# Will this change to a Trainium2 kernel pass its check?

The kernel runs 3 model parts in a row (w2v, aftf, olmo1) on the 8 cores of one Trainium2 chip. It is written with Tile and Bass and kept as a source tree under src/, which a build step joins into one file. The check builds it, runs it in the instruction-level simulator with the race detector on, and compares the outputs with a reference. The source before the change passes.

## The change

~~~diff
--- a/src/common/arena.py
+++ b/src/common/arena.py
@@ -17,7 +17,7 @@
         check(plan)
         base = nc.lookup_mloc(slab).addr
         self.t = {n: nc.alloc_sbuf_tensor_at(n, list(s), t, offset=base + o) for n, (o, s, t, _, _) in plan.items()}
-        for name, shape in (("y0_root", [1280, 1024]), ("y1_root", [512, 1024]), ("y2_root0", [256, 1024]), ("y2_root1", [256, 1024])):
+        for name, shape in (("y0_root", [1280, 1024]), ("y1_root0", [256, 1024]), ("y1_root1", [256, 1024]), ("y2_root0", [256, 1024]), ("y2_root1", [256, 1024])):
             self.t[name] = nc.dram_tensor(name, shape, BF16)
         self.pair = [nc.alloc_psum_tensor(f"pair{i}", [128, 2, 512], F32) for i in range(PAIRS)]
     def __getitem__(self, name):
--- a/src/schedule.py
+++ b/src/schedule.py
@@ -88,8 +88,8 @@
             gather(K, p.hd, p.h)
         mlp.run(K, B, (3,), (0, 1))
         fold = olmo1_fold.Fold(K, 1)
-        olmo1_fold.steps(K, fold, 8)
-    with exchange.round_of(K, 6, "p2_0_d0", "p2_0_d1", "z3_d", "pB_d0", "pB_d1", "y0_root"):
+        olmo1_fold.steps(K, fold, 6)
+    with exchange.round_of(K, 7, "p2_0_d0", "p2_0_d1", "z3_d", "pB_d0", "pB_d1", "y0_root", "y1_root0"):
         mlp.run(K, C, range(4), range(4), loads=olmo1_load.gate_up(K, "gate10", "gate11"))
         scatter(K, "p2_0_d0", "p2_0_s0")
         mlp.run(K, C, downs=range(4, 8))
@@ -97,6 +97,7 @@
         mlp.run(K, B, downs=(2, 3, 4), beside=fold, every=2)
         finish.run(K, C, ("stg2", 2))
         stores.send_stripes(K, a["y0_root"], w2v.A.stripes, a["yA"])
+        stores.send_rows(K, a["y1_root0"], a["y2"][0:32, :])
         olmo1_enter.run(K, a["y2"])
         mlp.run(K, B, downs=(5, 6))
         olmo1_enter.columns(K)
@@ -109,13 +110,13 @@
         z3()
         scatter(K, "pB_d0", "pB_s0")
         scatter(K, "pB_d1", "pB_s1")
-    names = ("p2_1_d0", "p2_1_d1", "p3_d0", "p3_d1", "y0_root", "y1_root", "y2_root0", "y2_root1")
+    names = ("p2_1_d0", "p2_1_d1", "p3_d0", "p3_d1", "y0_root", "y1_root1", "y2_root0", "y2_root1")
     with exchange.round_of(K, 8, *names):
         gateup.quarter(K, 0, olmo1_load.down(K, "dn00", "dn01"))
         for q in range(1, 4):
             gateup.quarter(K, q)
         load_(K, "olmo1_3", olmo1_load.down(K, "dn10", "dn11"))
-        stores.store(K, *stores.stripe_moves(K, a["y0_root"], w2v.A.stripes))
+        stores.store(K, *stores.stripe_moves(K, a["y0_root"], w2v.A.stripes), (K.outs[1][0:256, :], a["y1_root0"][:, :]))
         mlp.run(K, D, downs=range(8))
         scatter(K, "p2_1_d0", "p2_1_s0")
         scatter(K, "p2_1_d1", "p2_1_s1")
@@ -129,10 +130,11 @@
         down.total(K, 0)
         stores.send_rows(K, a["y2_root0"], a["y3"][:, 0:1024])
         finish.run(K, D)
-        stores.send_stripes(K, a["y1_root"], ((0, 1), (256, 1)), a["y2"])
+        stores.send_rows(K, a["y1_root1"], a["y2"][32:64, :])
         down.total(K, 1)
         stores.send_rows(K, a["y2_root1"], a["y3"][:, 1024:2048])
-    stores.store(K, (K.outs[2][:, 0:1024], a["y2_root0"][:, :]), *((K.outs[1][:, c : c + 512], a["y1_root"][:, c : c + 512]) for c in (0, 512)))
+    stores.store(K, (K.outs[2][:, 0:1024], a["y2_root0"][:, :]))
+    stores.store(K, (K.outs[1][256:512, :], a["y1_root1"][:, :]))
     stores.store(K, (K.outs[2][:, 1024:2048], a["y2_root1"][:, :]))
 def gather(K, dst, src, later=False):
     return exchange.gather(K, K.A[dst][:, :, :], K.A[src][:, :, :], later)
~~~

## Review

The diff splits y1_root into y1_root0 and y1_root1, cuts a step argument from 8 to 6 in src/schedule.py and changes a round count from 6 to 7. This look at the second half of src/schedule.py asks in what order the fold, the finish of C, the two sends and the later round stand.

~~~text
$ cat -n src/schedule.py | sed -n '60,139p'
60	        mlp.run(K, A, downs=range(4, 8))
61	        pA = scatter(K, "pA_d1", "pA_s1", later=True)
62	        attend.steps(K, both, 5)
63	        olmo1_fold.steps(K, fold, 5)
64	        pA()
65	        scatter(K, "mixB_d", "mixB_s")
66	        aftf_load.cast(K)
67	    with exchange.round_of(K, 5, "x1_d", "hB_d", "mix2_d", "h2_d0", "h2_d1"):
68	        finish.run(K, A, ("stg2", 0))
69	        enter.run(K, a["yA"])
70	        project.matmuls(K, B)
71	        project.columns(K, aftf_groups.ENTER)
72	        x1 = gather(K, "x1_d", "x1_s", later=True)
73	        project.norm(K, B)
74	        project.columns(K, B)
75	        x1()
76	        gather(K, "hB_d", "hB_s")
77	        near.flip(K)
78	        olmo1_fold.steps(K, fold)
79	        warm.run(K, 12)
80	        mix.run(K, aftf_load.late(K) + olmo1_load.gate_up(K, "up11"))
81	        scatter(K, "mix2_d", "mix2_s")
82	        mlp.run(K, B, (0, 1))
83	        project.matmuls(K, P, olmo1_load.gate_up(K, "up10"))
84	        project.norm(K, P)
85	        mlp.run(K, B, (2,))
86	        for p in (C, D):
87	            project.columns(K, p)
88	            gather(K, p.hd, p.h)
89	        mlp.run(K, B, (3,), (0, 1))
90	        fold = olmo1_fold.Fold(K, 1)
91	        olmo1_fold.steps(K, fold, 8)
92	    with exchange.round_of(K, 6, "p2_0_d0", "p2_0_d1", "z3_d", "pB_d0", "pB_d1", "y0_root"):
93	        mlp.run(K, C, range(4), range(4), loads=olmo1_load.gate_up(K, "gate10", "gate11"))
94	        scatter(K, "p2_0_d0", "p2_0_s0")
95	        mlp.run(K, C, downs=range(4, 8))
96	        scatter(K, "p2_0_d1", "p2_0_s1")
97	        mlp.run(K, B, downs=(2, 3, 4), beside=fold, every=2)
98	        finish.run(K, C, ("stg2", 2))
99	        stores.send_stripes(K, a["y0_root"], w2v.A.stripes, a["yA"])
100	        olmo1_enter.run(K, a["y2"])
101	        mlp.run(K, B, downs=(5, 6))
102	        olmo1_enter.columns(K)
103	        z3 = gather(K, "z3_d", "z3_s", later=True)
104	        mlp.run(K, B, downs=(7,))
105	        mlp.run(K, D, range(4))
106	        down.residual(K)
107	        olmo1_fold.steps(K, fold)
108	        warm.run(K, 20)
109	        z3()
110	        scatter(K, "pB_d0", "pB_s0")
111	        scatter(K, "pB_d1", "pB_s1")
112	    names = ("p2_1_d0", "p2_1_d1", "p3_d0", "p3_d1", "y0_root", "y1_root", "y2_root0", "y2_root1")
113	    with exchange.round_of(K, 8, *names):
114	        gateup.quarter(K, 0, olmo1_load.down(K, "dn00", "dn01"))
115	        for q in range(1, 4):
116	            gateup.quarter(K, q)
117	        load_(K, "olmo1_3", olmo1_load.down(K, "dn10", "dn11"))
118	        stores.store(K, *stores.stripe_moves(K, a["y0_root"], w2v.A.stripes))
119	        mlp.run(K, D, downs=range(8))
120	        scatter(K, "p2_1_d0", "p2_1_s0")
121	        scatter(K, "p2_1_d1", "p2_1_s1")
122	        finish.run(K, B)
123	        stores.send_stripes(K, a["y0_root"], w2v.B.stripes, a["yB"])
124	        for c in range(4):
125	            down.part(K, c)
126	            if c % 2:
127	                scatter(K, f"p3_d{c // 2}", f"p3_s{c // 2}")
128	        stores.store(K, *stores.stripe_moves(K, a["y0_root"], w2v.B.stripes))
129	        down.total(K, 0)
130	        stores.send_rows(K, a["y2_root0"], a["y3"][:, 0:1024])
131	        finish.run(K, D)
132	        stores.send_stripes(K, a["y1_root"], ((0, 1), (256, 1)), a["y2"])
133	        down.total(K, 1)
134	        stores.send_rows(K, a["y2_root1"], a["y3"][:, 1024:2048])
135	    stores.store(K, (K.outs[2][:, 0:1024], a["y2_root0"][:, :]), *((K.outs[1][:, c : c + 512], a["y1_root"][:, c : c + 512]) for c in (0, 512)))
136	    stores.store(K, (K.outs[2][:, 1024:2048], a["y2_root1"][:, :]))
137	def gather(K, dst, src, later=False):
138	    return exchange.gather(K, K.A[dst][:, :, :], K.A[src][:, :, :], later)
139	def scatter(K, dst, src, later=False):
~~~

Lines 91, 97 and 107 drain one fold in three portions, and line 118 now stores y1_root0 in the middle of a round. This look asks where src/ defines the stores helpers, round_of, Fold and steps, and which lines touch y2, y1_root or K.outs.

~~~text
$ grep -rnE 'def (send_stripes|send_rows|stripe_moves|store|round_of|steps)\b|class Fold|y1_root|K\.outs|"y2"|y0_root|Fold\(|beside' src
src/olmo1/down.py:23:            step = nc.tensor.transpose(ps[:, 32 * n : 32 * n + 32], a["y2"][0:32, 128 * n : 128 * n + 128], a["ident"][0:32, 0:32])
src/olmo1/down.py:26:        s.last(s.pe, a["y2"], a["ident"])
src/olmo1/fold.py:3:class Fold:
src/olmo1/fold.py:27:def steps(K, fold, n=None):
src/schedule.py:55:        fold = olmo1_fold.Fold(K, 0)
src/schedule.py:90:        fold = olmo1_fold.Fold(K, 1)
src/schedule.py:92:    with exchange.round_of(K, 6, "p2_0_d0", "p2_0_d1", "z3_d", "pB_d0", "pB_d1", "y0_root"):
src/schedule.py:97:        mlp.run(K, B, downs=(2, 3, 4), beside=fold, every=2)
src/schedule.py:99:        stores.send_stripes(K, a["y0_root"], w2v.A.stripes, a["yA"])
src/schedule.py:100:        olmo1_enter.run(K, a["y2"])
src/schedule.py:112:    names = ("p2_1_d0", "p2_1_d1", "p3_d0", "p3_d1", "y0_root", "y1_root", "y2_root0", "y2_root1")
src/schedule.py:118:        stores.store(K, *stores.stripe_moves(K, a["y0_root"], w2v.A.stripes))
src/schedule.py:123:        stores.send_stripes(K, a["y0_root"], w2v.B.stripes, a["yB"])
src/schedule.py:128:        stores.store(K, *stores.stripe_moves(K, a["y0_root"], w2v.B.stripes))
src/schedule.py:132:        stores.send_stripes(K, a["y1_root"], ((0, 1), (256, 1)), a["y2"])
src/schedule.py:135:    stores.store(K, (K.outs[2][:, 0:1024], a["y2_root0"][:, :]), *((K.outs[1][:, c : c + 512], a["y1_root"][:, c : c + 512]) for c in (0, 512)))
src/schedule.py:136:    stores.store(K, (K.outs[2][:, 1024:2048], a["y2_root1"][:, :]))
src/common/arena.py:20:        for name, shape in (("y0_root", [1280, 1024]), ("y1_root", [512, 1024]), ("y2_root0", [256, 1024]), ("y2_root1", [256, 1024])):
src/common/mlp.py:47:def run(K, p, ups=(), downs=(), beside=None, loads=(), every=1):
src/common/mlp.py:51:        if beside:
src/common/mlp.py:52:            beside.into(s, (4,))
src/common/mlp.py:57:                if beside and banks.i % every == 0:
src/common/mlp.py:58:                    beside.step()
src/common/exchange.py:7:def round_of(K, transfers, *filled):
src/common/stores.py:3:def send_stripes(K, dst, stripes, src):
src/common/stores.py:7:def send_rows(K, dst, src):
src/common/stores.py:9:def store(K, *moves):
src/common/stores.py:13:def stripe_moves(K, src, stripes):
src/common/stores.py:14:    return [(rows(K.outs[0], first, step, 0, 256), rows(src, first, step, 0, 256)) for first, step in stripes]
src/aftf/groups.py:8:        wdn="wdn2", ps=f"p2_{h}_s", pd=f"p2_{h}_d", x="xC", y="y2",
src/aftf/plan.py:29:    "y2": (42 * KB, (64, 1024), BF16, 15, 17),
src/w2v/attend.py:96:def steps(K, attend, n):
~~~

The list places round_of in src/common/exchange.py line 7 and the stores helpers in src/common/stores.py lines 3 to 14. This look at exchange.py asks what the number given to round_of counts, who increments and waits for it, and what the filled names allow.

~~~text
$ cat -n src/common/exchange.py | sed -n '1,70p'
1	from contextlib import contextmanager
2	from concourse import mybir
3	from concourse.replica_groups import get_cc_xor_peer_info
4	from src.common.section import whole
5	from src.common.types import CORES, GROUPS
6	@contextmanager
7	def round_of(K, transfers, *filled):
8	    outs = [whole(K.A[n]) for n in filled]
9	    with K.tc.collective(replica_groups=GROUPS, shared_outs=outs, sems=transfers) as cc:
10	        K.round = (cc, iter(cc.sems))
11	        yield
12	        assert next(K.round[1], None) is None, "the round has transfers left"
13	def send(K, dst, src, later, **how):
14	    cc, sems = K.round
15	    arrived = next(sems)
16	    with K.nc.named_scope("send_" + src.tensor.name):
17	        inc = cc.remote_dma_broadcast_einops(dst, src, remote_sem=arrived, **how)
18	        if later:
19	            return lambda: cc.wait_inc(arrived, inc, acquire=[dst], block_collective=True)
20	        cc.wait_inc(arrived, inc, acquire=[dst])
21	def gather(K, dst, src, later=False):
22	    flat = src if len(src.shape) == 2 else src.rearrange("p k t -> p (k t)")
23	    return send(K, dst, flat, later, repeat="R p c -> S p R c")
24	def scatter(K, dst, src, later=False):
25	    return send(K, dst, src, later, rearrange="R p S c -> S p R c")
26	def to_root(K, dst, parts):
27	    cc, sems = K.round
28	    arrived = next(sems)
29	    for place, src in parts(0):
30	        K.nc.sync.dma_start(out=place, in_=src)
31	    for arm in K.tc.SwitchCoreId([mybir.EngineType.Pool], n=128):
32	        rank = arm.logical % CORES
33	        if rank:
34	            peer = get_cc_xor_peer_info(arm.logical, rank)
35	            for place, src in parts(rank):
36	                cc.remote_dma(place, src, remote_sem=arrived, pid=peer.peer_pid, routing_id=peer.peer_routing_id, dma_engine_mask=peer.peer_dma_mask)
37	        else:
38	            masks = [get_cc_xor_peer_info(arm.logical + r, r).peer_dma_mask for r in range(1, CORES)]
39	            cc.wait_entry_barrier(synchronizes=[whole(dst)])
40	            cc.wait_inc(arrived, len(parts(0)) * sum(m.bit_count() for m in masks), acquire=[whole(dst)])
~~~

The list gave src/common/stores.py lines 3 to 14 for the sends and the output stores. This look at that file asks how many transfers each send issues, on which queue the store stands and what it waits for.

~~~text
$ cat -n src/common/stores.py | sed -n '1,40p'
1	from src.common import exchange
2	from src.w2v.config import rows
3	def send_stripes(K, dst, stripes, src):
4	    def parts(rank):
5	        return [(rows(dst, first, step, 32 * rank, 32), src[32 * h : 32 * h + 32, :]) for h, (first, step) in enumerate(stripes)]
6	    exchange.to_root(K, dst, parts)
7	def send_rows(K, dst, src):
8	    exchange.to_root(K, dst, lambda rank: [(dst[32 * rank : 32 * rank + 32, :], src)])
9	def store(K, *moves):
10	    with K.tc.If(K.rank == 0):
11	        for dst, src in moves:
12	            K.nc.sync.dma_start(out=dst, in_=src)
13	def stripe_moves(K, src, stripes):
14	    return [(rows(K.outs[0], first, step, 0, 256), rows(src, first, step, 0, 256)) for first, step in stripes]
~~~

stores.py line 8 gives send_rows one part per rank, and exchange.py takes one semaphore per send, at line 15 for a gather or scatter and at line 28 for a send to the root; lines 94 to 111 of schedule.py with the added send make seven sends, and lines 120 to 134 make eight. The list gave src/olmo1/fold.py lines 3 and 27. Which tiles and how many steps does Fold hold, and when?

~~~text
$ cat -n src/olmo1/fold.py | sed -n '1,45p'
1	from src.common.section import section
2	from src.common.types import ALU
3	class Fold:
4	    def __init__(self, K, c):
5	        self.K, self.c, self.i, self.scaled, self.added = K, c, 0, [], []
6	        self.todo = [(w, k) for w in ("up", "gate") for k in range(8)]
7	    def into(self, s, _):
8	        self.s = s
9	    def step(self):
10	        if self.i < len(self.todo):
11	            self.scaled.append(self.scale(*self.todo[self.i]))
12	        if 0 < self.i <= len(self.todo):
13	            self.add(*self.todo[self.i - 1])
14	        self.i += 1
15	    def scale(self, w, k):
16	        s, a, nc = self.s, self.K.A, self.K.nc
17	        high, g, t = a[f"{w}{self.c}1"], a["vec3"], a[f"ft{self.c}{self.i % 3}"]
18	        s.last(s.dve, high, g, t)
19	        s.dve.wait(*self.added[-2:-1])
20	        return s.dve.tick(nc.vector.tensor_scalar(out=t[:, :], in0=high[:, k, :], scalar1=g[:, 8 + k : 9 + k], scalar2=None, op0=ALU.mult))
21	    def add(self, w, k):
22	        s, a, nc = self.s, self.K.A, self.K.nc
23	        low, g, t = a[f"{w}{self.c}0"], a["vec3"], a[f"ft{self.c}{(self.i - 1) % 3}"]
24	        s.dve.wait(self.scaled[self.i - 1])
25	        s.last(s.dve, low, g, t)
26	        self.added.append(s.dve.tick(nc.vector.scalar_tensor_tensor(out=low[:, k, :], in0=low[:, k, :], scalar=g[:, k : k + 1], in1=t[:, :], op0=ALU.mult, op1=ALU.add)))
27	def steps(K, fold, n=None):
28	    left = len(fold.todo) + 1 - fold.i
29	    n = left if n is None else min(n, left)
30	    if not n:
31	        return
32	    with section(K, f"fold{fold.c}{fold.i}") as s:
33	        fold.into(s, None)
34	        for _ in range(n):
35	            fold.step()
~~~

fold.py line 6 sets sixteen scale items and lines 10 to 14 run scale i with add i-1, through ft tiles, up11, up10, gate11, gate10 and vec3. With six steps, two moves later. Where does each plan place these tiles and their neighbours, with which bounds of life?

~~~text
$ grep -rnE '^ *f?"[A-Za-z0-9_{}]+": \(|for .* in .*(range|\()|KB,|def check' src
src/olmo1/down.py:6:        for half, (clock, copy) in enumerate(((s.dve, nc.vector.tensor_copy), (s.act, nc.scalar.copy))):
src/olmo1/down.py:8:            for n in range(2):
src/olmo1/down.py:10:                for j in range(8):
src/olmo1/down.py:22:        for n in range(8):
src/olmo1/down.py:34:        for r in range(8):
src/olmo1/down.py:38:        for n in range(8):
src/olmo1/gateup.py:8:        for j in range(2):
src/olmo1/gateup.py:10:            for i, w in enumerate(("gate", "up")):
src/olmo1/gateup.py:11:                for c in range(8):
src/olmo1/plan.py:7:    **{n: (o * KB, (128, 8, 512), BF16, *SPAN[n]) for n, o in AT.items()},
src/olmo1/plan.py:8:    **{n: (o * KB, (128, 2, 2048), BF16, since, 17) for n, (o, since) in DOWN.items()},
src/olmo1/plan.py:9:    **{f"ft0{i}": ((16 + i) * KB, (128, 512), BF16, 6, 8) for i in range(3)},
src/olmo1/plan.py:10:    **{f"ft1{i}": ((102 + i) * KB, (128, 512), BF16, 9, 15) for i in range(3)},
src/olmo1/plan.py:11:    "z3_s": (67 * KB, (128, 8, 32), BF16, 15, 16),
src/olmo1/plan.py:12:    "z3_d": (135 * KB, (128, 8, 256), BF16, 11, 16),
src/olmo1/plan.py:13:    **{f"hid3_s{q}": ((62 + q) * KB, (128, 2, 256), BF16, 16, 17) for q in range(4)},
src/olmo1/plan.py:14:    "sg0": (193 * KB, (128, 256), F32, 16, 16),
src/olmo1/plan.py:15:    "sg1": (194 * KB, (128, 256), F32, 16, 16),
src/olmo1/plan.py:16:    "y1T": (66 * KB, (128, 256), BF16, 15, 17),
src/olmo1/plan.py:17:    **{f"p3_s{h}": ((102, 114)[h] * KB, (128, 8, 256), BF16, 17, 17) for h in range(2)},
src/olmo1/plan.py:18:    **{f"p3_d{h}": ((127 + 4 * h) * KB, (128, 8, 256), BF16, 16, 17) for h in range(2)},
src/olmo1/plan.py:19:    **{f"y3T{h}": ((67 * KB + 512, 66 * KB + 512)[h], (128, 256), BF16, 17, 17) for h in range(2)},
src/olmo1/plan.py:20:    "y3": (121 * KB, (32, 2048), BF16, 17, 17),
src/olmo1/plan.py:21:    "vec3": (197 * KB + 320, (128, 16), F32, 0, 15),
src/olmo1/plan.py:22:    "vec3_b": (197 * KB + 384, (128, 16), BF16, 0, 5),
src/olmo1/fold.py:6:        self.todo = [(w, k) for w in ("up", "gate") for k in range(8)]
src/olmo1/fold.py:34:        for _ in range(n):
src/olmo1/enter.py:18:        for half, clock in enumerate((s.dve, s.act)):
src/olmo1/enter.py:20:            for k in range(4):
src/schedule.py:86:        for p in (C, D):
src/schedule.py:115:        for q in range(1, 4):
src/schedule.py:124:        for c in range(4):
src/schedule.py:135:    stores.store(K, (K.outs[2][:, 0:1024], a["y2_root0"][:, :]), *((K.outs[1][:, c : c + 512], a["y1_root"][:, c : c + 512]) for c in (0, 512)))
src/common/warm.py:5:        for _ in range(n):
src/common/section.py:21:        self.clocks = [Clock(self, getattr(nc, e), sem) for e, sem in zip(ENGINES, sems)]
src/common/section.py:29:        for (clock, _), t in self.at_end.items():
src/common/arena.py:9:def check(plan):
src/common/arena.py:10:    rows = [(o, o + width(s, t), a, b, n) for n, (o, s, t, a, b) in plan.items()]
src/common/arena.py:11:    for i, (lo, hi, a, b, n) in enumerate(rows):
src/common/arena.py:19:        self.t = {n: nc.alloc_sbuf_tensor_at(n, list(s), t, offset=base + o) for n, (o, s, t, _, _) in plan.items()}
(212 lines in all)
~~~

src/olmo1/plan.py lines 7 to 10 take the weight tiles from AT, SPAN and DOWN, put ft10 to ft12 at 102 to 104 KB with bounds 9 to 15; line 21 holds vec3 to 15. This read asks which tables place up11, gate11, up10 and the dn tiles, and from which bound on.

~~~text
$ cat -n src/olmo1/plan.py | sed -n '1,24p'
1	from src.common.types import BF16, F32
2	KB = 1024
3	AT = {"gate00": 0, "gate01": 8, "up00": 46, "up01": 54, "gate10": 16, "gate11": 54, "up10": 8, "up11": 54}
4	SPAN = {"gate00": (2, 15), "up00": (2, 15), "gate01": (2, 8), "up01": (2, 8), "gate10": (11, 16), "up10": (9, 16), "gate11": (13, 15), "up11": (9, 12)}
5	DOWN = {"dn00": (70, 13), "dn01": (78, 13), "dn10": (165, 16), "dn11": (26, 16)}
6	PLAN = {
7	    **{n: (o * KB, (128, 8, 512), BF16, *SPAN[n]) for n, o in AT.items()},
8	    **{n: (o * KB, (128, 2, 2048), BF16, since, 17) for n, (o, since) in DOWN.items()},
9	    **{f"ft0{i}": ((16 + i) * KB, (128, 512), BF16, 6, 8) for i in range(3)},
10	    **{f"ft1{i}": ((102 + i) * KB, (128, 512), BF16, 9, 15) for i in range(3)},
11	    "z3_s": (67 * KB, (128, 8, 32), BF16, 15, 16),
12	    "z3_d": (135 * KB, (128, 8, 256), BF16, 11, 16),
13	    **{f"hid3_s{q}": ((62 + q) * KB, (128, 2, 256), BF16, 16, 17) for q in range(4)},
14	    "sg0": (193 * KB, (128, 256), F32, 16, 16),
15	    "sg1": (194 * KB, (128, 256), F32, 16, 16),
16	    "y1T": (66 * KB, (128, 256), BF16, 15, 17),
17	    **{f"p3_s{h}": ((102, 114)[h] * KB, (128, 8, 256), BF16, 17, 17) for h in range(2)},
18	    **{f"p3_d{h}": ((127 + 4 * h) * KB, (128, 8, 256), BF16, 16, 17) for h in range(2)},
19	    **{f"y3T{h}": ((67 * KB + 512, 66 * KB + 512)[h], (128, 256), BF16, 17, 17) for h in range(2)},
20	    "y3": (121 * KB, (32, 2048), BF16, 17, 17),
21	    "vec3": (197 * KB + 320, (128, 16), F32, 0, 15),
22	    "vec3_b": (197 * KB + 384, (128, 16), BF16, 0, 5),
23	}
~~~

The plan tables are in lines 3 to 8 of src/olmo1/plan.py, just read. The first grep put the fold's interleaved steps in src/common/mlp.py lines 47 to 58. How many steps are taken there beside downs 2, 3 and 4 with every=2, and how do the loads stand to them?

~~~text
$ cat -n src/common/mlp.py | sed -n '1,80p'
1	from src.common.section import section
2	from src.common.types import ACTF
3	def chunks(T):
4	    n = 8 if 8 * T <= 512 else 4
5	    return [(r, n) for r in range(0, 8, n)]
6	class Banks:
7	    def __init__(self, K, s):
8	        self.K, self.s, self.i, self.emptied = K, s, 0, []
9	    def take(self, n):
10	        self.s.pe.wait(*self.emptied[-2:-1] if self.i > 1 else ())
11	        self.i += 1
12	        return self.K.A.bank(6 + (self.i - 1) % 2)[:, 0:n]
13	    def give(self, mark):
14	        self.emptied.append(mark)
15	        return mark
16	def up(K, s, p, banks, tiles):
17	    nc, a, T = K.nc, K.A, p.T
18	    h, w, hid = a[p.hd], a[p.wup], a[p.hid]
19	    for j in tiles:
20	        for r0, nr in chunks(T):
21	            ps = banks.take(nr * T)
22	            for k in range(8):
23	                cols = h[:, r0 : r0 + nr, T * k : T * k + T]
24	                mm = nc.tensor.matmul(ps, lhsT=w[:, k, 128 * j : 128 * j + 128], rhs=cols, start=k == 0, stop=k == 7)
25	            s.act.wait(s.pe.tick(mm))
26	            b, out = a[p.vec][:, p.bup + j : p.bup + j + 1], hid[:, j, r0 * T : r0 * T + nr * T]
27	            s.last(s.pe, h, w)
28	            s.last(s.act, hid, a[p.vec], a.pair[3])
29	            banks.give(s.act.tick(nc.scalar.activation(out=out, in_=ps, func=ACTF.Gelu_apprx_tanh, bias=b)))
30	            yield
31	def down(K, s, p, banks, tiles):
32	    nc, a, T = K.nc, K.A, p.T
33	    w, hid = a[p.wdn], a[p.hid]
34	    s.pe.wait(*banks.emptied[-1:])
35	    for j in tiles:
36	        for r0, nr in chunks(T):
37	            ps = banks.take(nr * T)
38	            for k in range(4):
39	                mm = nc.tensor.matmul(ps, lhsT=w[:, k, 128 * j : 128 * j + 128], rhs=hid[:, k, r0 * T : r0 * T + nr * T], start=k == 0, stop=k == 3)
40	            e, copy = ((s.dve, nc.vector.tensor_copy), (s.act, nc.scalar.copy))[banks.i % 2]
41	            e.wait(s.pe.tick(mm))
42	            out = a[f"{p.ps}{j // 4}"]
43	            s.last(s.pe, w, hid)
44	            s.last(e, out, a.pair[3])
45	            banks.give(e.tick(copy(out[:, r0 : r0 + nr, T * (j % 4) : T * (j % 4) + T], ps.rearrange("p (s t) -> p s t", t=T))))
46	            yield
47	def run(K, p, ups=(), downs=(), beside=None, loads=(), every=1):
48	    a = K.A
49	    with section(K, f"mlp_{p.hid}_{len(ups)}{len(downs)}") as s:
50	        banks = Banks(K, s)
51	        if beside:
52	            beside.into(s, (4,))
53	        for steps in (up(K, s, p, banks, ups), down(K, s, p, banks, downs)):
54	            for _ in steps:
55	                if banks.i == 1:
56	                    K.stream.put(K, s, loads, (s.pe, 1))
57	                if beside and banks.i % every == 0:
58	                    beside.step()
~~~

Plan line 3 puts up11 and gate11 both at 54 KB, and line 4 keeps up11 to 12 and gate11 from 13; mlp.py lines 55 to 58 put the loads at the first bank and take fold steps at even banks.i for B, whose chunk count was not shown. The grep showed src/common/section.py. How does a section track or release such tiles?

~~~text
$ cat -n src/common/section.py | sed -n '1,60p'
1	from contextlib import contextmanager
2	ENGINES = ("tensor", "scalar", "vector", "gpsimd")
3	def whole(t):
4	    return t[tuple(slice(None) for _ in t.shape)]
5	class Clock:
6	    def __init__(self, section, engine, sem):
7	        self.section, self.engine, self.sem, self.n, self.seen = section, engine, sem, 0, {}
8	    def tick(self, step):
9	        step.then_inc(self.sem, 1)
10	        self.n += 1
11	        return self, self.n
12	    def wait(self, *marks):
13	        for clock, n in marks:
14	            if clock.section is self.section and self.seen.get(clock, 0) < n:
15	                self.seen[clock] = n
16	                self.engine.wait_ge(clock.sem, n)
17	class Section:
18	    def __init__(self, nc, sems, done):
19	        self.done, self.at_end, self.loads = done, {}, {}
20	        self.sp = Clock(self, nc.sync, None)
21	        self.clocks = [Clock(self, getattr(nc, e), sem) for e, sem in zip(ENGINES, sems)]
22	        self.pe, self.act, self.dve, self.pool = self.clocks
23	    def free(self, mark, *tensors):
24	        self.done.setdefault((mark[0].sem, mark[1]), []).extend(map(whole, tensors))
25	    def last(self, clock, *tensors):
26	        for t in tensors:
27	            self.at_end[clock, t.name] = t
28	    def close(self):
29	        for (clock, _), t in self.at_end.items():
30	            self.free((clock, clock.n), t)
31	        for c in self.clocks:
32	            if c.n:
33	                self.done.setdefault((c.sem, c.n), [])
34	@contextmanager
35	def section(K, name):
36	    done = {}
37	    with K.nc.named_scope(name), K.tc.tile_critical(name=name, done=done):
38	        s = Section(K.nc, K.sems, done)
39	        yield s
40	        s.close()
~~~

Continuing from mlp.py line 56, the loads of gate10 and gate11 go through K.stream.put. This look asks where put is defined, how it orders a load after earlier readers, and how gate_up builds the move.

~~~text
$ grep -rnE 'def (put|gate_up|down|load_|last|wait|tick|whole)\b|class (Stream|Clock)|stream|dma_start' src
src/olmo1/gateup.py:18:                    K.stream.put(K, s, loads, full)
src/olmo1/load.py:6:def gate_up(K, *names):
src/olmo1/load.py:13:def down(K, *names):
src/schedule.py:25:    a, load_ = K.A, K.stream.issue
src/common/section.py:3:def whole(t):
src/common/section.py:5:class Clock:
src/common/section.py:8:    def tick(self, step):
src/common/section.py:12:    def wait(self, *marks):
src/common/section.py:25:    def last(self, clock, *tensors):
src/common/stream.py:3:class Stream:
src/common/stream.py:7:    def put(self, K, s, loads, *marks):
src/common/stream.py:15:            K.nc.sync.dma_start(out=dst, in_=src, allow_slow_non_contiguous=bool(slow)).then_inc(sem, 16)
src/common/mlp.py:31:def down(K, s, p, banks, tiles):
src/common/mlp.py:56:                    K.stream.put(K, s, loads, (s.pe, 1))
src/common/project.py:13:                    K.stream.put(K, s, loads, s.pe.tick(mm))
src/common/exchange.py:30:        K.nc.sync.dma_start(out=place, in_=src)
src/common/context.py:4:from src.common.stream import Stream
src/common/context.py:12:    stream: Any = None
src/common/context.py:16:        self.stream = Stream(self.tc)
src/common/stores.py:12:            K.nc.sync.dma_start(out=dst, in_=src)
src/aftf/mix.py:33:        K.stream.put(K, s, loads, full)
src/aftf/load.py:2:from src.common.stream import blocked, folded
src/w2v/load.py:2:from src.common.stream import blocked, folded
src/w2v/load.py:28:    nc.scalar.dma_start(out=s[:, BUP : BUP + 4], in_=i["w2v_b_up"][:].rearrange("(j p) -> p j", p=128), allow_slow_non_contiguous=True)
src/w2v/load.py:31:        K.nc.scalar.dma_start(out=K.A["vec1_b"][:, c : c + n], in_=K.ins["w2v_" + name][:].rearrange("(p k) -> p k", k=n))
src/w2v/load.py:36:    nc.scalar.dma_start(out=a["bo1"][:, :], in_=i["w2v_b_o"][:].unsqueeze(0).broadcast_to([96, 1024]))
src/w2v/load.py:37:    nc.scalar.dma_start(out=a["bd1"][:, :], in_=i["w2v_b_down"][:].unsqueeze(0).broadcast_to([96, 1024]))
src/w2v/qkv.py:17:        K.stream.put(K, s, loads, full)
~~~

section.py line 37 makes each section a tile_critical with a done table, lines 28 to 33 fill it from s.last, and stream.py line 15 issues the load on the sync queue. This read of src/common/stream.py asks what the gate10 and gate11 loads wait for and which reader may see them.

~~~text
$ cat -n src/common/stream.py | sed -n '1,40p'
1	from src.common.section import section, whole
2	RING = 8
3	class Stream:
4	    def __init__(self, tc):
5	        self.ring = [tc.alloc_semaphore(f"load{i}") for i in range(RING)]
6	        self.turn = 0
7	    def put(self, K, s, loads, *marks):
8	        s.sp.wait(*marks)
9	        for tensor, dst, src, *slow in loads:
10	            sem = self.ring[self.turn % RING]
11	            n = s.loads.get(sem.num, 0)
12	            if self.turn >= RING:
13	                K.nc.sync.wait_ge(sem, n)
14	            s.loads[sem.num] = n + 16
15	            K.nc.sync.dma_start(out=dst, in_=src, allow_slow_non_contiguous=bool(slow)).then_inc(sem, 16)
16	            s.done.setdefault((sem, n + 16), []).append(whole(tensor))
17	            self.turn += 1
18	    def issue(self, K, name, loads):
19	        with section(K, "load_" + name) as s:
20	            self.put(K, s, loads)
21	def folded(K, name, src, k=8):
22	    t = K.A[name]
23	    return t, whole(t), K.ins[src][:, :].rearrange("(p k) n -> p k n", k=k)
24	def blocked(K, name, src):
25	    t = K.A[name]
26	    return t, whole(t), K.ins[src][:, :].rearrange("(k p) n -> p k n", p=128)
~~~

The stream file's lines 3 to 15 carry the load. This grep asks whether the library tracks SBUF by bytes or by tensor name when up11 is read after gate11 was loaded in the same place, and where lib/concourse decides that.

~~~text
$ grep -rnE 'stale|another tensor|uninitiali[sz]ed|unwritten|owner.*(read|tensor)|overlap.*(tensor|byte|alias)' lib/concourse
(library or docs, not printed)
~~~

stream.py lines 8 to 16 show no fold mark among the load's explicit marks; the lib/concourse lines did not show whether a read of another tensor's bytes is caught, so that stays open. up11 slices 6 and 7 now follow the gate11 load into the same 54 KB place in source order. Does the check report that read, or only differing outputs?

## Verdict

1. The change splits y1_root in two, sends C's half in the round that opens at schedule.py line 92, whose count goes from 6 to 7 transfers, and shortens fold 1's first run from 8 to 6 steps.
2. Counts: schedule.py lines 94 to 111 plus the new send give seven transfers. The round at line 113 keeps eight: one send replaces one. exchange.py takes one semaphore per send, at line 15 for gathers and scatters and at line 28 for sends to the root. This closes the count hazard.
3. Rows: stores.py lines 3 to 8 give stripes 0 and 256 the halves 0:32 and 32:64 of y2, at 32*rank. The new sends and stores keep that map.
4. The y1_root0 store follows its round's wait in source order (exchange.py line 40). The library side of round exit was not read; this stays open at low weight.
5. The fold weighs most. fold.py lines 6 to 20 scale up11 slice i at step i. Eight steps read slices 0 to 7 before line 93 loads gate11. Six steps leave slices 6 and 7 for line 97.
6. olmo1/plan.py line 3 puts up11 and gate11 both at 54 KB; line 4 ends up11's declared life at 12 and starts gate11's at 13. mlp.py lines 55 and 56 issue the load at the first bank of C. Thus the scale of slices 6 and 7 reads gate11's bytes under up11's name. arena.check compares declared lives and likely cannot see it.
7. Tile likely orders the later read after the load, so a race is less likely. The simulator likely reports a bad read; if not, outputs would be wrong.

Forecast: bad read.

## The check

~~~text
tile_stack_w2v_aftf_olmo1.py: 37 modules, 1237 lines
E   concourse.bass_interp.WorkerFailure: Worker process crashed during simulation: 1 (exit code 1), 2 (exit code 1), 3 (exit code 1), 4 (exit code 1), 6 (exit code 1), 8 (exit code 1)
E   Worker 1 raised RuntimeError: Attempt to read data for sbuf tensor timed_kernel/up11_208 (id: 121) accessed memory that's potentially conflicting with
E     - timed_kernel/gate11_206 (debug: Some(OpDebugInfo(OpDebugInfoData { op_name: None, tensorizer_id: None, filename: Some("tile_stack_w2v_aftf_olmo1.py"), lineno: Some(395), bass_funcname: Some("common_arena__Arena.__init__"), kernel_name: Some("test_tile_stack_w2v_aftf_olmo1:timed_kernel"), 
E    [len(self.mem_ids) = 149]
E   caused by RuntimeError: in instruction I-2169: OpDebugInfo(OpDebugInfoData { op_name: None, tensorizer_id: None, filename: Some("tile_stack_w2v_aftf_olmo1.py"), lineno: Some(741), bass_funcname: Some("olmo1_fold__Fold.scale"), kernel_name: Some("test_tile_stack_w2v_aftf_olmo1:timed_kernel/mlp_hidB_03"), 
E   (The other workers' errors are in this exception's `raised`, and on stderr.)
1 failed
~~~

## Finding the cause

The message names a read of up11 in Fold.scale, scope mlp_hidB_03, at bytes that gate11 had written: the hazard weighed most came true. This grep from that scale call asks which calls take fold steps in the changed src/ and where gate11 and up11 are named.

~~~text
$ grep -rnE '_fold\.steps|beside=fold|gate11|up11|y1_root' src
src/olmo1/plan.py:3:AT = {"gate00": 0, "gate01": 8, "up00": 46, "up01": 54, "gate10": 16, "gate11": 54, "up10": 8, "up11": 54}
src/olmo1/plan.py:4:SPAN = {"gate00": (2, 15), "up00": (2, 15), "gate01": (2, 8), "up01": (2, 8), "gate10": (11, 16), "up10": (9, 16), "gate11": (13, 15), "up11": (9, 12)}
src/schedule.py:56:        olmo1_fold.steps(K, fold, 10)
src/schedule.py:63:        olmo1_fold.steps(K, fold, 5)
src/schedule.py:78:        olmo1_fold.steps(K, fold)
src/schedule.py:80:        mix.run(K, aftf_load.late(K) + olmo1_load.gate_up(K, "up11"))
src/schedule.py:91:        olmo1_fold.steps(K, fold, 6)
src/schedule.py:92:    with exchange.round_of(K, 7, "p2_0_d0", "p2_0_d1", "z3_d", "pB_d0", "pB_d1", "y0_root", "y1_root0"):
src/schedule.py:93:        mlp.run(K, C, range(4), range(4), loads=olmo1_load.gate_up(K, "gate10", "gate11"))
src/schedule.py:97:        mlp.run(K, B, downs=(2, 3, 4), beside=fold, every=2)
src/schedule.py:100:        stores.send_rows(K, a["y1_root0"], a["y2"][0:32, :])
src/schedule.py:108:        olmo1_fold.steps(K, fold)
src/schedule.py:113:    names = ("p2_1_d0", "p2_1_d1", "p3_d0", "p3_d1", "y0_root", "y1_root1", "y2_root0", "y2_root1")
src/schedule.py:119:        stores.store(K, *stores.stripe_moves(K, a["y0_root"], w2v.A.stripes), (K.outs[1][0:256, :], a["y1_root0"][:, :]))
src/schedule.py:133:        stores.send_rows(K, a["y1_root1"], a["y2"][32:64, :])
src/schedule.py:137:    stores.store(K, (K.outs[1][256:512, :], a["y1_root1"][:, :]))
src/common/arena.py:20:        for name, shape in (("y0_root", [1280, 1024]), ("y1_root0", [256, 1024]), ("y1_root1", [256, 1024]), ("y2_root0", [256, 1024]), ("y2_root1", [256, 1024])):
~~~

The previous lines concern the fold calls; this look at check.log asks which instruction and scope the failed workers name besides worker 1, and whether another tensor or another kind of failure appears there.

~~~text
$ grep -rnE 'raised|Attempt to read|conflict|uninitialized|in instruction|Race|waiting for' check.log
17:RuntimeError: in instruction I-2169: OpDebugInfo(OpDebugInfoData { op_name: None, tensorizer_id: None, filename: Some("tile_stack_w2v_aftf_olmo1.py"), lineno: Some(741), bass_funcname: Some("olmo1_fold__Fold.scale"), kernel_name: Some("test_tile_stack_w2v_aftf_olmo1:timed_kernel/ml
33:RuntimeError: Attempt to read data for sbuf tensor timed_kernel/up11_208 (id: 121) accessed memory that's potentially conflicting with
37:RuntimeError: in instruction I-2169: OpDebugInfo(OpDebugInfoData { op_name: None, tensorizer_id: None, filename: Some("tile_stack_w2v_aftf_olmo1.py"), lineno: Some(741), bass_funcname: Some("olmo1_fold__Fold.scale"), kernel_name: Some("test_tile_stack_w2v_aftf_olmo1:timed_kernel/ml
53:RuntimeError: Attempt to read data for sbuf tensor timed_kernel/up11_208 (id: 121) accessed memory that's potentially conflicting with
57:RuntimeError: in instruction I-2169: OpDebugInfo(OpDebugInfoData { op_name: None, tensorizer_id: None, filename: Some("tile_stack_w2v_aftf_olmo1.py"), lineno: Some(741), bass_funcname: Some("olmo1_fold__Fold.scale"), kernel_name: Some("test_tile_stack_w2v_aftf_olmo1:timed_kernel/ml
73:RuntimeError: Attempt to read data for sbuf tensor timed_kernel/up11_208 (id: 121) accessed memory that's potentially conflicting with
77:RuntimeError: in instruction I-2169: OpDebugInfo(OpDebugInfoData { op_name: None, tensorizer_id: None, filename: Some("tile_stack_w2v_aftf_olmo1.py"), lineno: Some(741), bass_funcname: Some("olmo1_fold__Fold.scale"), kernel_name: Some("test_tile_stack_w2v_aftf_olmo1:timed_kernel/ml
93:RuntimeError: Attempt to read data for sbuf tensor timed_kernel/up11_208 (id: 121) accessed memory that's potentially conflicting with
97:RuntimeError: in instruction I-2169: OpDebugInfo(OpDebugInfoData { op_name: None, tensorizer_id: None, filename: Some("tile_stack_w2v_aftf_olmo1.py"), lineno: Some(741), bass_funcname: Some("olmo1_fold__Fold.scale"), kernel_name: Some("test_tile_stack_w2v_aftf_olmo1:timed_kernel/ml
113:RuntimeError: Attempt to read data for sbuf tensor timed_kernel/up11_208 (id: 121) accessed memory that's potentially conflicting with
117:RuntimeError: in instruction I-2169: OpDebugInfo(OpDebugInfoData { op_name: None, tensorizer_id: None, filename: Some("tile_stack_w2v_aftf_olmo1.py"), lineno: Some(741), bass_funcname: Some("olmo1_fold__Fold.scale"), kernel_name: Some("test_tile_stack_w2v_aftf_olmo1:timed_kernel/m
133:RuntimeError: Attempt to read data for sbuf tensor timed_kernel/up11_208 (id: 121) accessed memory that's potentially conflicting with
150:E   Worker 1 raised RuntimeError: Attempt to read data for sbuf tensor timed_kernel/up11_208 (id: 121) accessed memory that's potentially conflicting with
[cut]
~~~

The log showed instruction I-2169, Fold.scale, and the up11 read in every message printed, with no other tensor. The grep showed line 91 with 6 and line 93 loading gate11 ahead of line 97. This patch asks whether eight steps before that load let the check pass with the split sends kept.

The message names a read of up11 by Fold.scale in scope mlp_hidB_03 at bytes last written through gate11. src/olmo1/plan.py line 3 puts up11 and gate11 both at 54 KB, and line 4 ends up11's declared life at 12. fold.py line 6 makes items 0 to 7 the up slices, and step i scales item i. The change cut schedule.py line 91 from 8 steps to 6, so the steps before the load scale up11 slices 0 to 5. Line 93 then loads gate10 and gate11, and line 97 takes the next fold steps: items 6 and 7 read up11 where gate11 already lies. Step 7 scales the last up11 slice; its add and the pending add of slice 7 read up10 and an ft tile, so eight steps are enough.

~~~diff
--- a/src/schedule.py
+++ b/src/schedule.py
@@ -88,7 +88,7 @@
             gather(K, p.hd, p.h)
         mlp.run(K, B, (3,), (0, 1))
         fold = olmo1_fold.Fold(K, 1)
-        olmo1_fold.steps(K, fold, 6)
+        olmo1_fold.steps(K, fold, 8)
     with exchange.round_of(K, 7, "p2_0_d0", "p2_0_d1", "z3_d", "pB_d0", "pB_d1", "y0_root", "y1_root0"):
         mlp.run(K, C, range(4), range(4), loads=olmo1_load.gate_up(K, "gate10", "gate11"))
         scatter(K, "p2_0_d0", "p2_0_s0")
~~~

The up11 message should be gone, since the last scale of up11 then precedes the gate11 load at line 93. The check likely passes; the split of y1_root, whose round exit was not read in the library, is the remaining doubt.

~~~text
tile_stack_w2v_aftf_olmo1.py: 37 modules, 1237 lines
Relative error of output 0 in the simulator: 3.564e-03
Relative error of output 1 in the simulator: 4.761e-03
Relative error of output 2 in the simulator: 5.818e-03
1 passed
~~~

## Why

src/olmo1/plan.py line 3 places up11 and gate11 both at 54 KB. In its steps 0 to 7, fold 1 scales up11 slice i at step i, so eight steps in src/schedule.py line 91 put all eight scales ahead of the gate11 load of line 93. The change cut this to six, which left slices 6 and 7 to fold steps that follow the load in the source. The check stopped in Fold.scale, scope mlp_hidB_03, on a read of up11 at bytes that gate11 had written. Putting back 8, with the split of y1_root and its earlier send kept, made the check pass; this isolates the step count as the cause.

In these runs the kernel passed with all eight up11 scales ahead of the gate11 load in source order, and failed with two of them behind it.

Read before the verdict: src/schedule.py:60-139, src/common/exchange.py:1-70, src/common/stores.py:1-40, src/olmo1/fold.py:1-45, src/olmo1/plan.py:1-24, src/common/mlp.py:1-80, src/common/section.py:1-60, src/common/stream.py:1-40.
